# Will this change to a Trainium2 kernel pass its check?

The kernel runs 3 model parts in a row (falcon, hunyuan, whisper) on the 8 cores of one Trainium2 chip. It is written with Tile and Bass and kept as a source tree under src/, which a build step joins into one file. The check builds it, runs it in the instruction-level simulator with the race detector on, and compares the outputs with a reference. The source before the change passes.

## The change

~~~diff
--- a/src/hunyuan/ahead.py
+++ b/src/hunyuan/ahead.py
@@ -83,7 +83,7 @@
         k.stream.section("w_o", [k.wo.loads()])
     def w_cq():
         k.wcq = square(k, "w_cq", rows_apart)
-        k.stream.section("w_cq", [k.wcq.loads()[:3]])
+        k.stream.section("w_cq", [k.wcq.loads()])
     def w_mod2():
         k.wm2, plan_m2 = plan_wmod(k, "wmod2", 22 * 128, 11 * 128)
         k.stream.section("w_mod2", [plan_m2])
@@ -93,7 +93,7 @@
     for name, size, emit, free in (
         ("text", 4.0, text, [f.down_pe[3, 2]]), ("w_o", 4.0, w_o, []),
         ("own_rows", 0.3, lambda: load_own_rows(k, k.nc.sync), [settled]), ("w_mod2", 0.5, w_mod2, [f.added[3]]),
-        ("w_cq", 2.2, w_cq, [*turned, f.down_pe[3, 0]]),
+        ("w_cq", 4.0, w_cq, [*turned, f.down_pe[3, 0]]),
     ):
         last = ops[name] = f.load("h_" + name, size, emit, [last, *free], prio=61)
     return ops["text"]
--- a/src/hunyuan/plan.py
+++ b/src/hunyuan/plan.py
@@ -39,10 +39,9 @@
     self_attention(k, second, lambda: turn_vectors(k))
 def load_w_co(k, store):
     k.stream.after_arrival("w_co", [], k.mixg[1][:])
-    k.stream.section("w_cq_rest", [k.wcq.loads()[3:]])
     store()
     k.wco = square(k, "w_co", rows_apart)
-    k.stream.section("w_co", [k.wco.loads()[:3]])
+    k.stream.section("w_co", [k.wco.loads()])
 def to_x1(k):
     nc = k.nc
     nc.scalar.preload_act_table_set("natural_log_exp_and_others")
@@ -86,7 +85,7 @@
     pt.append(cross_turn(k, 0, p[0]))
     wm345, plan_m345 = plan_wmod(k, "wmod345", 33 * 128, 33 * 128)
     k.wup = Weight(k, "w_up", rows_apart(k.ins["w_up"]), KT, HID, 3)
-    k.stream.after_arrival("wm345", [*plan_m345, *k.wco.loads()[3:], *k.wup.loads()], k.Vall[:])
+    k.stream.after_arrival("wm345", [*plan_m345, *k.wup.loads()], k.Vall[:])
     p.append(cross_scores(k, 2))
     cross_values(k, 0, pt[0])
     cq_norm(k, 3, q2[3])
@@ -98,14 +97,14 @@
     turn_mix2(k, 0, 5)
     cross_values(k, 2, pt[2])
     pt.append(cross_turn(k, 3, p[3]))
-    part345 = k.keep("part345", [128, 33])
-    mod_matvec(k, wm345, k.cols, part345[:])
-    k.exchange.broadcast(k.m345[:], part345[:], "sent", repeat="R p t -> S p R t")
     accs = [k.bank("coacc", [128, 4, OWN], F32) for _ in range(3)]
     co_part(k, accs, 0, 5)
     load_next()
     cross_values(k, 3, pt[3])
     turn_mix2(k, 5, 8)
+    part345 = k.keep("part345", [128, 33])
+    mod_matvec(k, wm345, k.cols, part345[:])
+    k.exchange.broadcast(k.m345[:], part345[:], "sent", repeat="R p t -> S p R t")
     co_part(k, accs, 5, 8)
     turn_mix2(k, 8, KT)
     warm_pe(k, 1, 4)
--- a/src/whisper/loads.py
+++ b/src/whisper/loads.py
@@ -20,9 +20,9 @@
     w_o = [Load(k.w_oO, [(k.w_oO[:, 0::2], wo[0:128]), (k.w_oO[:, 1::2], wo[192:320])])]
     w_o += [Load(k.w_oC, [(k.w_oC[:].rearrange("p q c -> p (q c)"), mid)])]
     w_qkv = [w.load(0) for w in k.w_qkv]
-    k.rest = [k.w_ck.loads(), w_o, load_frames(k, range(AHEAD, NF)), k.w_cq.loads() + k.w_cv.loads()]
+    k.rest = [w_o, load_frames(k, range(AHEAD, NF)), k.w_cq.loads() + k.w_cv.loads()]
     k.first += [load.tile[:] for load in [*w_qkv, *k.w_ck.loads(), *k.w_cq.loads(), *k.w_cv.loads()]]
-    k.stream.section("whisper", [vectors(k), w_qkv])
+    k.stream.section("whisper", [vectors(k), w_qkv, k.w_ck.loads()])
 def load_rest(k):
     k.stream.section("whisper_rest", k.rest)
     k.first += [tile[:] for tile in (k.w_oO, *k.mem.values())]
~~~

## Review

The change itself moves loads of w_cq, w_co and w_ck into earlier sections and moves the wm345 matvec. In which order does src/hunyuan/plan.py emit the sections of Hunyuan's loads, and where does wco get its tiles?

~~~text
$ cat -n src/hunyuan/plan.py | sed -n '1,80p'
1	from src.common.base import ACTF, ALU, BF, F32, block
2	from src.common.evacuate import spread
3	from src.common.exchange import Block
4	from src.common.handover import Rows
5	from src.common.weights import Weight, rows_apart
6	from src.hunyuan.attention import self_attention
7	from src.hunyuan.config import D, E, H, HALF, HID, HT, KT, M_TXT, NT, OWN, SL
8	from src.hunyuan.context import warm_pe
9	from src.hunyuan.cross import (
10	    alloc_cross, co_part, cq_group, cq_norm, cross_scores, cross_turn, cross_values, text_share, turn_mix2,
11	)
12	from src.hunyuan.ffn import alloc_ffn, prepare_up, up_first, up_second
13	from src.hunyuan.mod import mod_finish, mod_matvec, plan_wmod
14	from src.hunyuan.norm2 import centre, deviation, own_gate, residual_rows
15	from src.hunyuan.oproj import o_group, residual_base, square, turn_mix
16	from src.hunyuan.qkv import plan_wqkv
17	from src.hunyuan.vectors import plan_early_vectors, turn_vectors
18	def plan_first(k):
19	    k.wm01, plan_m01 = plan_wmod(k, "wmod01", 0, 22 * 128, pieces=2)
20	    vectors = plan_early_vectors(k)
21	    plan = [vectors[0:2], plan_m01[0:1], plan_m01[1:2], plan_m01[2:], vectors[2:], plan_wqkv(k)]
22	    return 3.0, lambda: k.stream.section("hunyuan", plan)
23	def take_rows(k, outbuf, stored):
24	    k.x = [outbuf[t // 2].view(D, 4 * (t % 2), 4) for t in range(NT)]
25	    k.x_stored = stored
26	def open_first(k, outbuf):
27	    k.Kall = k.keep("Kall", [128, 8, 2, M_TXT], BF, "early")
28	    k.Vall = k.keep("Vall", [128, 8, 2, 2, E + 1], BF, "early")
29	    k.mixg = [k.keep(f"mixg{hf}", [HALF, 8, SL], BF, "early") for hf in range(2)]
30	    k.m2, k.m345 = (k.keep(f"mall{n}", [128, 8, n]) for n in (11, 33))
31	    k.exchange.open(Block([k.m2, k.Kall, k.Vall, *k.mixg, outbuf], 7))
32	def to_self_attention(k):
33	    k.cols = [block(j) for j in range(33)]
34	    part2 = k.keep("part2", [128, 11])
35	    def second():
36	        mod_matvec(k, k.wm2, k.cols[0:KT], part2[:])
37	        k.exchange.broadcast(k.m2[:], part2[:], "sent", repeat="R p t -> S p R t")
38	        text_share(k)
39	    self_attention(k, second, lambda: turn_vectors(k))
40	def load_w_co(k, store):
41	    k.stream.after_arrival("w_co", [], k.mixg[1][:])
42	    k.stream.section("w_cq_rest", [k.wcq.loads()[3:]])
43	    store()
44	    k.wco = square(k, "w_co", rows_apart)
45	    k.stream.section("w_co", [k.wco.loads()[:3]])
46	def to_x1(k):
47	    nc = k.nc
48	    nc.scalar.preload_act_table_set("natural_log_exp_and_others")
49	    k.xpT = k.keep("xpT", [128, KT, OWN])
50	    k.x1T = k.keep("x1T", [128, KT, OWN], F32, "early")
51	    k.x1b = k.keep("x1b", [128, KT, OWN], BF, "early")
52	    k.mixT = k.keep("mixT", [128, KT, OWN], BF, "early")
53	    k.u = k.ring("u", [128, 4, OWN], F32, 2, "early")
54	    mod_finish(k, k.m2[:], k.modT[:, 0:KT], k.vecT[:, 0:KT])
55	    residual_base(k)
56	    warm_pe(k, 9, 7)
57	    turn_mix(k, 0)
58	    turn_mix(k, 1)
59	    for g in range(0, KT, 4):
60	        o_group(k, g)
61	def to_x2(k, load_next):
62	    nc = k.nc
63	    k.rstd = k.keep("rstd", [128, OWN])
64	    k.qc = k.at("qc", [E, H, OWN], BF)
65	    k.cT = k.at("cT", [128, 2, KT, HALF], BF)
66	    k.x2rows = k.at("x2rows", [OWN, D], BF)
67	    k.rall = k.at("rall", [128, 8, OWN], F32)
68	    k.x2tok = k.at("x2tok", [128, NT, SL], BF)
69	    k.cAll = [k.at("cAll", [128, 8, KT, HALF], BF, plus=8448 * hf) for hf in range(2)]
70	    k.recv = [k.at("recv0", [128, 8, SL], BF)]
71	    k.outg = [Rows(k.at("outg0", [128, 8, SL], BF))]
72	    k.exchange.open(Block([k.m345, *k.cAll, k.rall, k.x2tok, k.recv[0], k.outg[0]], 9))
73	    k.x2T = k.xpT
74	    alloc_cross(k)
75	    q2 = [cq_group(k, 0)]
76	    b0 = k.vcol["b_co"]
77	    nc.vector.tensor_tensor(k.x1T[:], k.x1T[:], spread(k.vecT[:, b0:b0 + KT], OWN), ALU.add)
78	    q2.append(cq_group(k, 1))
79	    cq_norm(k, 0, q2[0])
80	    q2.append(cq_group(k, 2))
~~~

plan.py imports Weight and rows_apart from src/common/weights.py. How many loads does loads() return for a weight, and does each call allocate tiles or only name them?

~~~text
$ cat -n src/common/weights.py | sed -n '1,70p'
1	from src.common.base import BF, P
2	from src.common.stream import Load
3	from src.common.tensor import chain
4	def rows_apart(src):
5	    return src.rearrange("(t p) c -> p t c", p=P)
6	def rows_along(src, n):
7	    return src.rearrange("(p t) c -> p t c", t=n)
8	class Weight:
9	    def __init__(self, k, key, src, n, cols, per=None, whole=False, plus=0, name=None, frame=None):
10	        self.n, self.cols, self.per = n, cols, per or n
11	        self.src = src if callable(src) else lambda t0, m: src[:, t0 : t0 + m, :]
12	        def place(t0, m):
13	            if key in k.memory.places:
14	                return k.at(key, [P, m, cols], BF, name, plus + 2 * cols * t0)
15	            return k.keep(name or key, [P, m, cols], BF, frame)
16	        one, self.chunks = place(0, n) if whole else None, []
17	        for t0 in range(0, n, self.per):
18	            m = min(self.per, n - t0)
19	            tile = one if whole else place(t0, m)
20	            self.chunks.append((tile, tile[:, t0 : t0 + m, :] if whole else tile[:], t0, m))
21	    def row(self, t):
22	        _, part, t0, _ = self.chunks[t // self.per]
23	        return part[:, t - t0, :]
24	    def load(self, i, queue=None, cols=None):
25	        tile, part, t0, m = self.chunks[i]
26	        if cols is None:
27	            return Load(tile, [(part, self.src(t0, m))], queue)
28	        return Load(tile, [(part[:, :, cols], self.src(t0, m)[:, :, cols])], queue)
29	    def loads(self, split=1):
30	        if split == 1:
31	            return [self.load(i) for i in range(len(self.chunks))]
32	        width = self.cols // split
33	        ranges = [slice(lo, lo + width) for lo in range(0, self.cols, width)]
34	        return [self.load(i, cols=cols) for i in range(len(self.chunks)) for cols in ranges]
35	    def _ends(self, ts, last):
36	        return dict(first=ts[0] == 0, last=ts[-1] == self.n - 1 if last is None else last)
37	    def stationary(self, nc, out, act, cols=slice(None), ts=None, last=None):
38	        ts = ts or range(self.n)
39	        return chain(nc, out, [(self.row(t)[:, cols], act(t)) for t in ts], **self._ends(ts, last))
40	    def moving(self, nc, out, act, cols=slice(None), ts=None, last=None):
41	        ts = ts or range(self.n)
42	        return chain(nc, out, [(act(t), self.row(t)[:, cols]) for t in ts], **self._ends(ts, last))
~~~

loads() returns one load per chunk; place() takes a fixed place when the key is in k.memory.places, otherwise k.keep. Where are the places of w_cq, w_co, wm345, w_up and w_o set?

~~~text
$ grep -rnE 'w_cq|w_co\b|wmod345|wmod2|w_up|"w_o"|places|def square|def at\b|def keep|def ahead' src
src/hunyuan/config.py:19:        "w_up": cols, "b_up": vec, "w_down": rows,
src/hunyuan/plan.py:40:def load_w_co(k, store):
src/hunyuan/plan.py:41:    k.stream.after_arrival("w_co", [], k.mixg[1][:])
src/hunyuan/plan.py:42:    k.stream.section("w_cq_rest", [k.wcq.loads()[3:]])
src/hunyuan/plan.py:44:    k.wco = square(k, "w_co", rows_apart)
src/hunyuan/plan.py:45:    k.stream.section("w_co", [k.wco.loads()[:3]])
src/hunyuan/plan.py:87:    wm345, plan_m345 = plan_wmod(k, "wmod345", 33 * 128, 33 * 128)
src/hunyuan/plan.py:88:    k.wup = Weight(k, "w_up", rows_apart(k.ins["w_up"]), KT, HID, 3)
src/hunyuan/ahead.py:82:        k.wo = square(k, "w_o", lambda src: rows_along(src, KT))
src/hunyuan/ahead.py:83:        k.stream.section("w_o", [k.wo.loads()])
src/hunyuan/ahead.py:84:    def w_cq():
src/hunyuan/ahead.py:85:        k.wcq = square(k, "w_cq", rows_apart)
src/hunyuan/ahead.py:86:        k.stream.section("w_cq", [k.wcq.loads()[:3]])
src/hunyuan/ahead.py:88:        k.wm2, plan_m2 = plan_wmod(k, "wmod2", 22 * 128, 11 * 128)
src/hunyuan/ahead.py:94:        ("text", 4.0, text, [f.down_pe[3, 2]]), ("w_o", 4.0, w_o, []),
src/hunyuan/ahead.py:96:        ("w_cq", 2.2, w_cq, [*turned, f.down_pe[3, 0]]),
src/hunyuan/oproj.py:9:def square(k, name, order):
src/whisper/cross_attn.py:11:    k.w_cq.moving(nc, rows[:], lambda a: k.lnB[:, a, 0:2], last=False)
src/whisper/cross_attn.py:30:    k.w_cq.moving(nc, ps[:], lambda a: k.X1[:, a, :])
src/whisper/config.py:15:    for n in ("w_q", "w_k", "w_v", "w_o", "w_cq", "w_co", "w_up"):
src/whisper/mlp.py:13:        k.w_up.stationary(nc, k.upgb_ps[:, m, :], lambda a: k.lnB[:, a, 2:4], slice(m, None, NM), last=False)
src/whisper/mlp.py:46:        k.w_up.stationary(nc, ups[m][:], lambda a: k.X2[:, a, :], slice(m, None, NM))
src/whisper/loads.py:17:    k.w_cq = weight(k, "w_cq", CW, frame=early)
src/whisper/loads.py:18:    wo = ins["w_o"][:, :].rearrange("(i r) c -> r i c", r=320)
src/whisper/loads.py:19:    mid = ins["w_o"][:, :].rearrange("(i r) c -> i r c", r=320)[:, 128:192].rearrange("i (s q) c -> i s (q c)", q=2)
src/whisper/loads.py:23:    k.rest = [k.w_ck.loads(), w_o, load_frames(k, range(AHEAD, NF)), k.w_cq.loads() + k.w_cv.loads()]
src/whisper/loads.py:24:    k.first += [load.tile[:] for load in [*w_qkv, *k.w_ck.loads(), *k.w_cq.loads(), *k.w_cv.loads()]]
src/whisper/loads.py:45:    wco = k.ins["w_co"][:, :].rearrange("(i r) c -> r i c", r=320)
src/whisper/loads.py:46:    k.w_up = weight(k, "w_up", UP, 2, whole=True)
src/whisper/loads.py:50:    return co + k.w_up.loads() + k.w_down.loads()
src/whisper/context.py:13:    def ahead(self, name, shape, dtype):
src/whisper/context.py:17:def keep_warm(k, n, bank):
src/schedule.py:16:    def ahead(*args):
src/schedule.py:23:    hunyuan.load_w_co(h, lambda: falcon.store_last(f))
src/common/arena.py:45:    def __init__(self, arena, places, kept, banks, **frames):
src/common/arena.py:46:        self.arena, self.places, self.banks = arena, places, banks
src/common/arena.py:50:    def at(self, key, shape, dtype, name=None, plus=0):
src/common/arena.py:51:        return self.arena.tile(name or key, shape, dtype, self.places[key] + plus)
src/common/arena.py:52:    def keep(self, name, shape, dtype, frame=None):
src/common/arena.py:59:        if key in self.places:
(72 lines in all)
~~~

That grep showed 39 of 72 lines: keep at src/common/arena.py line 52, square at src/hunyuan/oproj.py line 9; the table of places was not among them. What do at and keep do about an older tile in the same bytes?

~~~text
$ cat -n src/common/arena.py | sed -n '1,80p'
1	from src.common.base import bytes_of
2	from src.common.layout import END
3	BANK = 2048
4	class Arena:
5	    def __init__(self, tc, stack):
6	        self.sbuf = stack.enter_context(tc.sbuf_pool(name="arena", bufs=1))
7	        self.psum = stack.enter_context(tc.psum_pool(name="banks", bufs=1))
8	        self.serial = 0
9	    def _name(self, name):
10	        self.serial += 1
11	        return f"{name}_{self.serial}"
12	    def tile(self, name, shape, dtype, offset):
13	        assert offset + bytes_of(shape, dtype) <= END, (name, shape, offset)
14	        return self.sbuf.tile(list(shape), dtype, name=self._name(name), offset=offset)
15	    def bank(self, name, shape, dtype, bank):
16	        return self.psum.tile(list(shape), dtype, name=self._name(name), offset=BANK * bank)
17	class Frame:
18	    def __init__(self, arena, spans):
19	        self.arena, self.spans = arena, [list(span) for span in spans]
20	    def take(self, size):
21	        for span in self.spans:
22	            if span[0] + size <= span[1]:
23	                span[0] += size
24	                return span[0] - size
25	        raise MemoryError(f"{size} bytes, left: {self.spans}")
26	    def tile(self, name, shape, dtype):
27	        return self.arena.tile(name, shape, dtype, self.take(bytes_of(shape, dtype)))
28	class Ring:
29	    def __init__(self, arena, name, shape, dtype, offset=0, n=1, banks=None):
30	        self.arena, self.name, self.shape, self.dtype = arena, name, shape, dtype
31	        self.offset, self.banks, self.turn = offset, banks, 0
32	        self.n = n if banks is None else len(banks)
33	    def next(self):
34	        k, self.turn = self.turn % self.n, self.turn + 1
35	        if self.banks is not None:
36	            return self.arena.bank(self.name, self.shape, self.dtype, self.banks[k])
37	        return self.arena.tile(self.name, self.shape, self.dtype, self.offset + k * bytes_of(self.shape, self.dtype))
38	class Turns:
39	    def __init__(self, tiles):
40	        self.tiles, self.turn = tiles, 0
41	    def next(self):
42	        self.turn += 1
43	        return self.tiles[(self.turn - 1) % len(self.tiles)]
44	class Memory:
45	    def __init__(self, arena, places, kept, banks, **frames):
46	        self.arena, self.places, self.banks = arena, places, banks
47	        self.kept = Frame(arena, kept)
48	        self.frames = {name: Frame(arena, spans) for name, spans in frames.items()}
49	        self.taken = dict.fromkeys(banks, 0)
50	    def at(self, key, shape, dtype, name=None, plus=0):
51	        return self.arena.tile(name or key, shape, dtype, self.places[key] + plus)
52	    def keep(self, name, shape, dtype, frame=None):
53	        return self.frame(frame).tile(name, shape, dtype)
54	    def frame(self, name):
55	        return self.kept if name is None else self.frames[name]
56	    def ring(self, key, shape, dtype, n=1, frame=None):
57	        if key in self.banks:
58	            return Ring(self.arena, key, shape, dtype, banks=self.banks[key])
59	        if key in self.places:
60	            return Ring(self.arena, key, shape, dtype, self.places[key], n)
61	        return Ring(self.arena, key, shape, dtype, self.frame(frame).take(n * bytes_of(shape, dtype)), n)
62	    def bank(self, key, shape, dtype, at=None, name=None):
63	        if at is None:
64	            banks = self.banks[key]
65	            at = banks[self.taken[key] % len(banks)]
66	            self.taken[key] += 1
67	        return self.arena.bank(name or key, shape, dtype, at)
~~~

Arena.tile passes an explicit offset to an SBUF pool and Arena.bank one to a PSUM pool, and END comes from src/common/layout.py. What does src/hunyuan/oproj.py do in square, and how are w_co, w_cq and w_o chunked?

~~~text
$ cat -n src/hunyuan/oproj.py | sed -n '1,70p'
1	import concourse.bass as bass
2	from src.common.base import ALU, BF, F32, block
3	from src.common.evacuate import ACT, DVE, copy, spread
4	from src.common.ordering import scoped
5	from src.common.stream import Load
6	from src.common.tensor import turn
7	from src.common.weights import Weight
8	from src.hunyuan.config import D, HALF, KT, NT, OWN
9	def square(k, name, order):
10	    return Weight(k, name, order(k.ins[name]), KT, D, 2)
11	@scoped
12	def load_own_rows(k, queue):
13	    src = k.x_stored.rearrange("(t s j) n -> t s j n", s=8, j=16)
14	    k.xown = k.keep("xown", [OWN, D], BF, "early")
15	    own = bass.ds(k.core.on(queue), 1)
16	    rows = [(k.xown[16 * t:16 * t + 16, :], src[t, own, :, 0:D].rearrange("o j n -> (o j) n")) for t in range(NT)]
17	    k.stream.plain(Load(k.xown, rows, queue))
18	@scoped
19	def residual_base(k):
20	    nc = k.nc
21	    k.gb = k.keep("gb", [128, KT])
22	    nc.vector.tensor_tensor(k.gb[:], k.modT[:, 0:KT], k.vecT[:, k.vcol["b_o"]:k.vcol["b_o"] + KT], ALU.mult)
23	    for m0, m1 in ((0, 6), (6, KT)):
24	        tp = k.bank("xot", [128, 8, OWN], BF)
25	        turn(nc, [(tp[:, m - m0, :], k.xown[:, block(m)]) for m in range(m0, m1)], k.ident)
26	        nc.vector.tensor_tensor(k.xpT[:, m0:m1, :], tp[:, 0:m1 - m0, :], spread(k.gb[:, m0:m1], OWN), ALU.add)
27	@scoped
28	def turn_mix(k, hf):
29	    nc = k.nc
30	    tp = k.bank("mxt", [128, KT, HALF], BF)
31	    mg = k.mixg[hf][:].rearrange("p r f -> p (r f)")
32	    turn(nc, [(tp[:, t, :], mg[:, t::KT]) for t in range(KT)], k.ident)
33	    copy(nc, (ACT, DVE)[hf], k.mixT[:, :, HALF * hf:HALF * hf + HALF], tp[:])
34	@scoped
35	def o_group(k, g):
36	    nc = k.nc
37	    n = min(4, KT - g)
38	    acc = k.bank("acc", [128, 4, OWN], F32)
39	    for mm in range(n):
40	        cols = block(g + mm)
41	        k.wo.stationary(nc, acc[:, mm, :], lambda kt: k.mixT[:, kt, :], cols)
42	    u = k.u.next()
43	    nc.vector.tensor_tensor(u[:, 0:n, :], acc[:, 0:n, :], spread(k.modT[:, g:g + n], OWN), ALU.mult)
44	    nc.vector.tensor_tensor(k.x1T[:, g:g + n, :], u[:, 0:n, :], k.xpT[:, g:g + n, :], ALU.add)
45	    copy(nc, ACT, k.x1b[:, g:g + n, :], k.x1T[:, g:g + n, :])
~~~

square makes chunks of 2 of the KT rows, so slices [:3] and [3:] of loads() split one weight by chunk. src/common/layout.py was named by the arena. Which offsets does it give to w_cq, w_co, w_o, wmod345, w_up and to the tiles around them?

~~~text
$ cat -n src/common/layout.py | sed -n '1,80p'
1	KB = 1024
2	END = 207 * KB + 512
3	SHARED = (209920, END)
4	FALCON = dict(
5	    w_up0=0, w_up1=16 * KB,
6	    x_late=0,
7	    h_in=16 * KB,
8	    w_o=32 * KB,
9	    mix_in=48 * KB,
10	    outbuf=32 * KB,
11	    own=76 * KB,
12	    h2=64 * KB,
13	    x2=80 * KB,
14	    mix_src=88 * KB,
15	    x=92 * KB, xn=100 * KB, h=108 * KB, w_qkv=124 * KB, v=148 * KB, ka=153 * KB, qa=161 * KB, pt=169 * KB,
16	    mix=181 * KB, junk=182 * KB,
17	    w_up2=92 * KB, w_up3=108 * KB, w_down1=124 * KB, w_down2=140 * KB, recv=156 * KB, part=168 * KB,
18	    rest=181 * KB,
19	)
20	FALCON_KEPT = [(189 * KB, SHARED[0])]
21	FALCON_BANKS = dict(acc=(0, 1), s0=(2,), s1=(3,), st=(4,), pv=(6, 7))
22	R4 = 0
23	R0 = R4 + 24640
24	R5 = R0 + 32768
25	E1 = R5 + 13824
26	R2 = E1 + 21440
27	R1 = R2 + 34144
28	R3 = R1 + 30976
29	E2 = R3 + 16896
30	E3 = E2 + 23904
31	HUNYUAN = dict(
32	    wmod01=R2, bm01r=R2 + 11264, wqkv=R2 + 16896, bqkvr=R2 + 28512, cond=R2 + 29568, hrows=R2 + 29920,
33	    bqkv=R2 - 1056, sq=R2 - 1568, ss=R2 - 1184, hT=R2, zn=R2 + 30048, wmod2=R3 + 9856, z=R3 + 5632,
34	    w_o=R1, w_cq=R0, w_co=R2, qT=R4, kT=R4 + 3072, V=R4 + 6144, pt=R4 + 8288, mix=R4 + 22112,
35	    memx=R3, wckv=R5 + 8192,
36	    wmod345=R0, p=R4, cpt=R4 + 4096, mix2=R4 + 7168, mix2T=R4 + 9984, q2=R4 + 12096, x2b=R4 + 13632, csq=R4 + 15744,
37	    qc=R5, cT=R5 + 3072, x2rows=R5 + 5184, rall=R5 + 8000, x2tok=R5 + 11072, cAll=R3,
38	    w_up=R1, part=R1 + 16896, w_down=R0, gate=R0 + 16896, hid=R0 + 22528,
39	    t4=R4, o=R4 + 5632, xb=R4 + 7168, u3=R4 + 17856, recv0=R1 + 25344, outg0=R1 + 28160, recv=R2, outg=R2 + 16896,
40	)
41	EARLY = [(E1, R2 - 1568), (E2, E3)]
42	HUNYUAN_KEPT = [(E3, SHARED[0])]
43	HUNYUAN_BANKS = dict(
44	    condT=(5,), modps=(6, 7, 3), b01ps=(5,), bqkvps=(6,), turnh=(4,), turnv=(0,),
45	    tp=(4, 5, 6, 7),
46	    se=(0, 1, 2, 0, 1, 5), s=(0, 1), st=(2, 4), row=(7,), pv=(6,),
47	    xot=(1, 2), mxt=(3,), acc=(0, 1, 2),
48	    cacc=(0, 1), cs=(3, 4, 7, 3, 0, 1, 4, 7), css=(2,), ctp=(5,), cpv=(6,), m2t=(2,), coacc=(0, 1, 7),
49	    mean=(3,), var=(4,), gps=(6,), bps=(5,), xps=(6, 7),
50	    up=(0, 1, 2, 3, 4, 5), dn=(6, 7, 6, 0, 1, 2) + (0, 1) * 6,
51	)
52	WHISPER = dict(
53	    mem0=R2, mem1=R2 + 2560, mem2=R2 + 5120,
54	    memT=R1, w_up=R0, w_down=R2, w_coO=R0 + 22528, w_coC=R0 + 25088,
55	)
56	WHISPER_EARLY = [(E1, R2), (E2, E3), (R4 + 9280, R4 + 17856)]
57	WHISPER_BESIDE = [(R3, E2), (R1 + 7680, R1 + 16896), (R5, R5 + 11072), (R4 + 17856, R0), (R0 + 31744, R5),
58	                  (R0 + 16896, R0 + 22528), (R2 + 16896, R2 + 19712)]
59	WHISPER_BEHIND = [(R1 + 16896, R1 + 25344), (R0 + 26368, R0 + 31744), (R0 + 12800, R0 + 16896), (R4, R4 + 9280),
60	                  (R2 + 12800, R2 + 16896), (R2 + 19712, R1)]
61	WHISPER_KEPT = WHISPER_BESIDE + WHISPER_BEHIND
62	WHISPER_BANKS = dict(
63	    lnA=(5,), hT=(7, 5), b_qkv=(2,), xres=(3,), qk=(6,), v=(7,),
64	    qkT=(5,), qkcT=(7,), s=(6, 5, 7), sPT=(6,), smix=(5,),
65	    ahead=(2, 0, 1), memT=(0, 1), kv=(2, 3, 4), kv_late=(6, 7),
66	    x=(5, 6), gram=(7,),
67	    cqrows=(0,), cqgb=(5,), cq=(7,), cqT=(7,), cqcT=(5,),
68	    cs=(0, 3), PT=(0, 3, 1, 4), norm=(0,), co=(2,), coc=(5,),
69	    upgb=(4,), x2t=(7,), up=(0, 1, 2, 3, 4), dn=(7, 5, 0), ln3=(6,), red=(4,),
70	)
71	def _apart(what, spans):
72	    spans = sorted(spans)
73	    for (_, end), (start, _) in zip(spans, spans[1:]):
74	        assert end <= start, (what, end, start)
75	def _of(places, **sizes):
76	    return [(places[key], places[key] + size) for key, size in sizes.items()]
77	def check():
78	    for kept in (FALCON_KEPT, HUNYUAN_KEPT + EARLY, WHISPER_KEPT + WHISPER_EARLY):
79	        _apart("spans of a layer", kept + [SHARED])
80	    down = _of(FALCON, w_up0=32 * KB, outbuf=32 * KB, h2=12 * KB, own=3 * KB, x2=8 * KB, w_down1=32 * KB,
~~~

layout.py puts w_cq at R0 = 0 + 24640, w_co at R2, w_up and w_o at R1, wmod345 at R0, and Falcon's outbuf at 32 KB inside w_cq's span. What does src/schedule.py, which holds load_w_co at line 23, order between Falcon's last store, the Hunyuan phases and Whisper's first loads?

~~~text
$ cat -n src/schedule.py | sed -n '1,60p'
1	from src.common.exchange import Block
2	from src.falcon import plan as falcon
3	from src.falcon.context import Falcon
4	from src.falcon.down import gather_last
5	from src.hunyuan import plan as hunyuan
6	from src.hunyuan.ahead import plan_ahead, receive
7	from src.hunyuan.context import Hunyuan
8	from src.hunyuan.ffn import Down
9	from src.whisper import plan as whisper
10	from src.whisper.context import Whisper
11	from src.whisper.frames import AHEAD, load_ahead, turn_ahead
12	from src.whisper.loads import load_first as load_whisper
13	def run(program):
14	    f, h, w = Falcon(program), Hunyuan(program), Whisper(program)
15	    falcon.up_to_gelu(f)
16	    def ahead(*args):
17	        hunyuan.take_rows(h, f.outbuf, f.out)
18	        return plan_ahead(h, *args)
19	    falcon.down_and_out(f, lambda: receive(h), lambda: hunyuan.plan_first(h), ahead)
20	    hunyuan.open_first(h, f.outbuf[3])
21	    gather_last(f)
22	    hunyuan.to_self_attention(h)
23	    hunyuan.load_w_co(h, lambda: falcon.store_last(f))
24	    hunyuan.to_x1(h)
25	    hunyuan.to_x2(h, lambda: load_ahead(w))
26	    pieces = [lambda: turn_ahead(w, 0), lambda: [turn_ahead(w, f) for f in range(1, AHEAD)]]
27	    down = Down(h)
28	    hunyuan.ffn_up(h, down, pieces, load_next=lambda: load_whisper(w))
29	    tiles = [*hunyuan.down_tiles(h), *whisper.receive_tiles(w)]
30	    program.exchange.open(Block(tiles, 11 + 20))
31	    whisper.take_rows(w, h.outg[0])
32	    whisper.start(w)
33	    whisper.to_x1(w, down)
34	    whisper.to_cross_mix(w, down)
35	    whisper.to_output(w)
~~~

schedule.py runs gather_last after open_first(h, f.outbuf[3]), then self-attention, then load_w_co with store_last. Open hazard: chunks 3 to 5 of w_cq cover other bytes of outbuf than chunks 0 to 2. What are outbuf's size and parts in src/falcon/down.py?

~~~text
$ cat -n src/falcon/down.py | sed -n '1,80p'
1	from concourse import bass
2	from src.common.base import ALU, BF, F32, P
3	from src.common.evacuate import ACT
4	from src.common.exchange import Move
5	from src.common.handover import Rows
6	from src.common.layout import KB
7	from src.common.planner import Later, act_us, dve_us, mm_us
8	from src.common.topology import ALL_ENGINES, FAR_ENGINES, NEAR_ENGINES, xor_index
9	from src.common.weights import Weight, rows_apart
10	from src.falcon.config import DC, KF, NS
11	def plan_load_w_down(k, i, deps, prio, pace=None):
12	    def cols_of_peer(t, n):
13	        cols = bass.ds(xor_index(k.core.on(k.nc.sync) % 4, i) * DC, DC)
14	        return rows_apart(k.ins["w_down"][t * P : (t + n) * P, cols])
15	    key = ("w_up1", "w_down1", "w_down2", "w_up0")[i]
16	    k.w_down[i] = w = Weight(k, key, cols_of_peer, KF, DC, 4, whole=True, name=f"w_down{i}")
17	    plain = lambda part: lambda: k.stream.plain(w.load(part))
18	    k.ready_down[i] = [k.load(f"w_down{i}.{part}", 0.5, plain(part), deps, prio=prio, pace=pace) for part in range(4)]
19	def _matmuls(k, s, i, acc, f0=0, count=KF):
20	    hid = lambda f: k.hid[s][:, f, :]
21	    return k.w_down[i].moving(k.nc, acc.opened()[:], hid, ts=range(f0, f0 + count))
22	def _plan_own(k, s, bank, rest, waits):
23	    nc, tag = k.nc, f"down{s}"
24	    acc = Later(lambda: k.acc(bank, (P, DC), name="down"))
25	    def step(f0):
26	        pe = lambda: _matmuls(k, s, 0, acc, f0, 4)
27	        return f"{tag}.0.{f0}", mm_us(DC, 4), pe, [k.hid_ready[s][f0 // 4], k.ready_down[0][f0 // 4]]
28	    first, k.down_pe[s, 0] = k.plan.accumulate(bank, [step(f0) for f0 in range(0, KF, 4)], 50 + s, scope=tag)
29	    op, done, last = k.ops(tag), k.own[s], k.down_pe[s, 0]
30	    if s < NS - 1:
31	        final = lambda: nc.vector.tensor_tensor(done[:], acc[:], rest[:], ALU.add)
32	        return op(f"{tag}.final", {"dve": (0.1 + dve_us(DC), final)}, [last, *waits], 5, closes=[first])
33	    add = lambda: nc.vector.tensor_tensor(rest[:], acc[:], rest[:], ALU.add)
34	    added = op(f"{tag}.own", {"dve": (0.1 + dve_us(DC), add)}, [last, k.down_base[s]], 5, closes=[first])
35	    final = lambda: nc.vector.tensor_copy(done[:], rest[:])
36	    return op(f"{tag}.final", {"dve": (dve_us(DC), final)}, [added, *waits], 60)
37	def _plan_for_peer(k, s, i, bank, rest, waits):
38	    nc, tag = k.nc, f"down{s}"
39	    op, name = k.ops(tag), f"{tag}.{i}"
40	    acc = Later(lambda: k.acc(bank, (P, DC), name="down"))
41	    part = k.at("part", [P, DC], BF, f"part{s}_{i}", plus=(3 * s + i - 1) * DC * 2)
42	    def section():
43	        in_ = acc.open()[:]
44	        reads = [k.hid[s][:], k.w_down[i].chunks[0][0][:]]
45	        k.drain.run(f"down{s}_{i}", reads, [(lambda: _matmuls(k, s, i, acc), acc[:], ACT, part[:], part[:], in_)])
46	    k.down_pe[s, i] = a = op(name, {"pe": (mm_us(DC, KF), section)}, [*k.hid_ready[s], *k.ready_down[i]], 50 + s, opens=bank)
47	    b = op(name + ".copy", {"act": (act_us(DC), lambda: None)}, [a], 9, closes=[a])
48	    def plan(rank):
49	        return [Move.of(ALL_ENGINES if i == 1 else NEAR_ENGINES, part[:], [(rank ^ i, k.recv[s][:, i - 1, :])])]
50	    lag = 3.0 if s < NS - 1 else 16.0
51	    k.copied[s, i] = b
52	    c = k.send(name + ".send", lambda: k.exchange.deliver(plan, "all", [k.recv[s][:, i - 1, :]]), [b], 8, lag)
53	    add = lambda: nc.vector.tensor_tensor(rest[:], rest[:], k.recv[s][:, i - 1, :], ALU.add)
54	    return op(name + ".add", {"dve": (dve_us(DC), add)}, [c, *waits], 50 + s)
55	def plan_down(k, s):
56	    nc, tag = k.nc, f"down{s}"
57	    rest = k.at("rest", [P, DC], F32, f"rest{s}", plus=s * 2 * KB)
58	    add = lambda: nc.vector.tensor_tensor(rest[:], k.x2[s][:], k.b_down[:], ALU.add)
59	    k.down_base[s] = got = k.ops(tag)(f"{tag}.base", {"dve": (0.6, add)}, [k.hid_ready[s][0]], 50 + s)
60	    for i, bank in ((1, "acc"), (2, "s0"), (3, "acc")):
61	        k.added[s] = got = _plan_for_peer(k, s, i, bank, rest, [got])
62	    return _plan_own(k, s, "s1", rest, [got])
63	def make_outbuf(k):
64	    k.outbuf = [Rows(k.at("outbuf", [P, 8, DC], BF, f"outbuf{s}", plus=8 * s * KB)) for s in range(NS)]
65	    k.own = [k.at("own", [P, DC], BF, f"own{s}", plus=s * KB) for s in range(NS - 1)] + [k.outbuf[NS - 1][:, 0, :]]
66	    k.nc.vector.memset(k.outbuf[NS - 1][:], 0.0)
67	def plan_gather(k, s, ready):
68	    gather = lambda: k.outbuf[s].share(k.exchange, k.own[s][:], "all")
69	    k.here[s] = k.send(f"gather{s}", gather, [ready], 5, (10.0, 11.0, 8.0)[s])
70	def gather_last(k):
71	    lanes = lambda rank, _: ALL_ENGINES if rank < 4 else FAR_ENGINES
72	    with k.nc.named_scope("gather3"):
73	        k.outbuf[NS - 1].to_rank0(k.exchange, k.own[NS - 1][:], lanes, group="sent")
74	def store_ops(k, s):
75	    def store(g):
76	        row = (2 * s + g) * P
77	        return lambda: k.outbuf[s].store(k.nc.sync, k.out[row : row + P, :], 4 * g, 4)
78	    return [store(g) for g in range(2)]
79	def plan_store(k, s):
80	    ops = enumerate(store_ops(k, s))
~~~

down.py puts outbuf block s at 32 KB + 8s KB, so w_cq, 24640 + 30976 = 55616, ends below block 3 at 57344. Which bytes does load_ahead, now ahead of the matvec, allocate in src/whisper/frames.py?

~~~text
$ cat -n src/whisper/frames.py | sed -n '1,60p'
1	from src.common.base import BF
2	from src.common.evacuate import ACT, copy
3	from src.common.ordering import scoped
4	from src.common.stream import Load
5	from src.common.tensor import turn
6	from src.whisper.config import D, NF, NK
7	AHEAD = 3
8	def load_frames(k, fs):
9	    rows = k.ins["mem"][:, :].rearrange("(f p) d -> p f d", p=128)
10	    return [Load(k.mem[f], [(k.mem[f][:], rows[:, f])]) for f in fs]
11	def load_ahead(k):
12	    k.mem = {f: k.at(f"mem{f}", [128, D], BF) for f in range(AHEAD)}
13	    k.memT = {}
14	    k.stream.section("mem", [load_frames(k, range(AHEAD))])
15	def turn_frames(k, f, half, ps):
16	    k.last = turn(k.nc, [(ps[:, a, :], k.mem[f][:, 5 * half + a :: NK]) for a in range(5)], k.ident)
17	    return k.memT[f][:, 5 * half : 5 * half + 5, :]
18	@scoped
19	def turn_ahead(k, f):
20	    k.memT[f] = k.keep(f"memT{f}", [128, NK, 128], BF, "early")
21	    for half in range(2):
22	        ps = k.bank("ahead", [128, 5, 128], BF)
23	        copy(k.nc, ACT, turn_frames(k, f, half, ps), ps[:])
24	def alloc_frames(k):
25	    for f in range(AHEAD, NF):
26	        k.memT[f] = k.at("memT", [128, NK, 128], BF, f"memT{f}", plus=2560 * (f - AHEAD))
~~~

load_ahead places mem0 to mem2 at R2 to R2 + 7680, none of them in wmod345's R0 span; it does overlie w_co's first two chunks. New hazard: layout.py gives modps banks (6, 7, 3) and coacc (0, 1, 7), and the matvec now follows co_part(0, 5). Which modps banks does each mod_matvec take, who else calls it, and which rows of w_co does co_part(0, 5) read?

~~~text
$ grep -rnE 'mod_matvec|matvec_steps|"modps"|k\.wco\b|k\.wcq\b|"coacc"|def hold|hold\(|exchange\.broadcast|m345|memx|w_ck\b' src
src/hunyuan/cross.py:12:    k.memx = k.at("memx", [128, 2, D_TXT], BF)
src/hunyuan/cross.py:15:        Load(k.memx, [(k.memx[:], k.ins["mem"].rearrange("(t p) n -> p t n", p=128))]),
src/hunyuan/cross.py:16:        Load(k.wckv, [(k.wckv[:, i, :, :], rows_along(k.ins[n], 8)) for i, n in enumerate(("w_ck", "w_cv"))]),
src/hunyuan/cross.py:19:    mem = lambda kk: [k.memx[:, i, 4 * g + kk::8] for i in range(2)]
src/hunyuan/cross.py:41:    k.exchange.broadcast(k.Kall[0:E], k.kc[0:E], "sent", repeat="R p h k -> S p R h k")
src/hunyuan/cross.py:42:    k.exchange.broadcast(k.Vall[:], k.vc[:], "sent", repeat="R p t h e -> S p R t h e")
src/hunyuan/cross.py:67:                w, opens = k.wcq.row(kt)[:, c0:c0 + m], i == 0 and kt == 0
src/hunyuan/cross.py:131:                w, opens = k.wco.row(kt)[:, block(g + mm)], mm == 0 and kt == 0
src/hunyuan/config.py:18:        "w_ck": cols, "w_cv": cols, "b_ck": vec, "b_cv": vec,
src/hunyuan/norm2.py:50:    k.exchange.broadcast(k.x2tok[:], k.x2rows[:], "sent", rearrange="R (t j) (S n) -> S (R j) t n", sizes={"j": 16, "n": SL})
src/hunyuan/plan.py:13:from src.hunyuan.mod import mod_finish, mod_matvec, plan_wmod
src/hunyuan/plan.py:30:    k.m2, k.m345 = (k.keep(f"mall{n}", [128, 8, n]) for n in (11, 33))
src/hunyuan/plan.py:36:        mod_matvec(k, k.wm2, k.cols[0:KT], part2[:])
src/hunyuan/plan.py:37:        k.exchange.broadcast(k.m2[:], part2[:], "sent", repeat="R p t -> S p R t")
src/hunyuan/plan.py:42:    k.stream.section("w_cq_rest", [k.wcq.loads()[3:]])
src/hunyuan/plan.py:44:    k.wco = square(k, "w_co", rows_apart)
src/hunyuan/plan.py:45:    k.stream.section("w_co", [k.wco.loads()[:3]])
src/hunyuan/plan.py:72:    k.exchange.open(Block([k.m345, *k.cAll, k.rall, k.x2tok, k.recv[0], k.outg[0]], 9))
src/hunyuan/plan.py:87:    wm345, plan_m345 = plan_wmod(k, "wmod345", 33 * 128, 33 * 128)
src/hunyuan/plan.py:89:    k.stream.after_arrival("wm345", [*plan_m345, *k.wco.loads()[3:], *k.wup.loads()], k.Vall[:])
src/hunyuan/plan.py:102:    mod_matvec(k, wm345, k.cols, part345[:])
src/hunyuan/plan.py:103:    k.exchange.broadcast(k.m345[:], part345[:], "sent", repeat="R p t -> S p R t")
src/hunyuan/plan.py:104:    accs = [k.bank("coacc", [128, 4, OWN], F32) for _ in range(3)]
src/hunyuan/plan.py:118:        k.exchange.broadcast(k.cAll[0][:, :, k0:k1, :], k.cT[:, 0, k0:k1, :], "sent", repeat="R p m t -> S p R m t")
src/hunyuan/plan.py:120:    k.exchange.broadcast(k.rall[:], k.rstd[:], "sent", repeat="R p t -> S p R t")
src/hunyuan/plan.py:121:    k.exchange.broadcast(k.cAll[1][:], k.cT[:, 1, :, :], "sent", repeat="R p m t -> S p R m t")
src/hunyuan/plan.py:126:    mod_finish(k, k.m345[:, :, 0:2 * KT], k.modT[:, KT:3 * KT], k.vecT[:, KT:3 * KT])
src/hunyuan/plan.py:128:    mod_finish(k, k.m345[:, :, 2 * KT:3 * KT], k.modT[:, 3 * KT:4 * KT], k.vecT[:, 3 * KT:4 * KT])
src/hunyuan/mod.py:39:def matvec_steps(k, pieces, cols, part):
src/hunyuan/mod.py:42:        ps.append(k.bank("modps", [128, len(pieces) * n, 2], F32))
src/hunyuan/mod.py:51:def mod_matvec(k, pieces, cols, part):
src/hunyuan/mod.py:52:    for _, _, emit in matvec_steps(k, pieces, cols, part):
src/hunyuan/attention.py:64:        k.exchange.broadcast(k.mixg[hf][:], k.units[2 * hf]["mix"][:], "sent", alone=hf == 1,
src/hunyuan/ffn.py:66:                k.exchange.broadcast(k.recv[tt][:], part[:], "down" if tt else "sent", **how)
src/hunyuan/ffn.py:80:                hold(nc.sync, r[:])
src/hunyuan/ahead.py:9:from src.hunyuan.mod import matvec_steps, mod_finish, plan_wmod, silu_steps
src/hunyuan/ahead.py:34:    matvec = matvec_steps(k, k.wm01, [slice(t, D, KT) for t in range(KT)], part01[:])
src/hunyuan/ahead.py:36:    gather = lambda: k.exchange.broadcast(k.m01[:], part01[:], "all", repeat="R p t -> S p R t")
src/hunyuan/ahead.py:85:        k.wcq = square(k, "w_cq", rows_apart)
src/hunyuan/ahead.py:86:        k.stream.section("w_cq", [k.wcq.loads()[:3]])
(60 lines in all)
~~~

The list has three matvecs, ahead.py line 34 and plan.py lines 36 and 102, so modps banks come as 6, 7 and then 3; the co_part row range was not shown. What do cross_scores, cross_values, turn_mix2 and co_part read and in which banks, in src/hunyuan/cross.py from line 57?

~~~text
$ cat -n src/hunyuan/cross.py | sed -n '57,136p'
57	def cq_group(k, g):
58	    nc = k.nc
59	    acc = k.cacc.next()
60	    split = 8 if g == 0 else KT
61	    slots = []
62	    for k0, k1 in ((0, split), (split, KT)):
63	        for i in range(4):
64	            c0 = E * (4 * g + i)
65	            m = min(128, D - c0)
66	            for kt in range(k0, k1):
67	                w, opens = k.wcq.row(kt)[:, c0:c0 + m], i == 0 and kt == 0
68	                slots.append((acc[0:m, i, :], w, k.x1b[:, kt, :], opens, kt == KT - 1))
69	    accumulate(nc, slots)
70	    hs = slice(4 * g, 4 * g + 4)
71	    nc.vector.tensor_tensor(k.qc[0:E, hs, :], acc[0:E, :, :], spread(k.headT[:, 4 + 4 * g:8 + 4 * g], OWN), ALU.add)
72	    q2 = k.q2.next()
73	    nc.scalar.activation(q2[:], k.qc[0:E, hs, :], ACTF.Square)
74	    return q2
75	@scoped
76	def cq_norm(k, g, q2):
77	    nc = k.nc
78	    hs = slice(4 * g, 4 * g + 4)
79	    ss = k.bank("css", [OWN, 4], F32)
80	    for i in range(4):
81	        nc.tensor.matmul(ss[:, i:i + 1], q2[:, i, :], k.ones[0:E, 0:1], start=True, stop=True)
82	    rsqrt_act(nc, k.rq[:, hs], ss[:], 1.0 / E, k.eps)
83	@scoped
84	def cross_scores(k, g):
85	    nc = k.nc
86	    neg = k.cneg.next()
87	    sc = []
88	    for i in range(0, 4, 2):
89	        s = k.csps.next()
90	        for j in range(2):
91	            h = 4 * g + i + j
92	            nc.tensor.matmul(s[:, j, :], k.qc[0:E, h, :], k.Kall[0:E, h // 2, h % 2, :], start=True, stop=True)
93	        row_max(nc, neg[:, i:i + 2], s[:], negate=True)
94	        sc.append(s)
95	    nc.vector.tensor_tensor(neg[:], neg[:], k.rq[:, 4 * g:4 * g + 4], ALU.mult)
96	    p = k.p.next()
97	    for i in range(4):
98	        h = 4 * g + i
99	        exp_rows(nc, p[:, i, :], sc[i // 2][:, i % 2, :], neg[:, i:i + 1], k.rq[:, h:h + 1])
100	    return p
101	@scoped
102	def cross_turn(k, g, p):
103	    nc = k.nc
104	    tp = k.bank("ctp", [128, 8, OWN], BF)
105	    turn(nc, [(tp[:, 2 * i + j, :], p[:, i, block(j)]) for i in range(4) for j in range(2)], k.ident)
106	    pt = k.cpt.next()
107	    copy(nc, DVE, pt[:], tp[:])
108	    return pt
109	@scoped
110	def cross_values(k, g, pt):
111	    nc = k.nc
112	    pv = k.bank("cpv", [OWN, 4, E + 1], F32)
113	    for i in range(4):
114	        h = 4 * g + i
115	        chain(nc, pv[:, i, :], [(pt[:, 2 * i + j, :], k.Vall[:, h // 2, j, h % 2, :]) for j in range(2)])
116	    divide_by_sums(nc, k.mix2[:, 4 * g:4 * g + 4, :], pv, k.crec.next()[:])
117	@scoped
118	def turn_mix2(k, m0, m1):
119	    nc = k.nc
120	    m2 = k.mix2[:].rearrange("p h e -> p (h e)")
121	    tp = k.bank("m2t", [128, 8, OWN], BF)
122	    turn(nc, [(tp[:, m - m0, :], m2[:, block(m)]) for m in range(m0, m1)], k.ident)
123	    copy(nc, DVE, k.mix2T[:, m0:m1, :], tp[:, 0:m1 - m0, :])
124	@scoped
125	def co_part(k, accs, k0, k1):
126	    for g in range(0, KT, 4):
127	        n = min(4, KT - g)
128	        slots = []
129	        for mm in range(n):
130	            for kt in range(k0, k1):
131	                w, opens = k.wco.row(kt)[:, block(g + mm)], mm == 0 and kt == 0
132	                slots.append((accs[g // 4][:, mm, :], w, k.mix2T[:, kt, :], opens, kt == KT - 1))
133	        accumulate(k.nc, slots)
134	        if k1 == KT:
135	            co_finish(k, accs[g // 4], g, n)
136	def co_finish(k, acc, g, n):
~~~

cross.py line 131 reads row kt of w_co, so co_part(0, 5) reads chunks 0 to 2, and bank 3 of the moved matvec is not coacc's. Open: w_co chunks 3 to 5, R2 + 16896 to R2 + 30976, overlie wqkv, bqkvr, cond and hrows. Who reads those, and is any of them read after load_w_co?

~~~text
$ grep -rnE 'k\.wqkv|bqkvr|k\.cond\b|k\.hrows|qkv_matmul\(|qk_turn\(|head_vector_steps\(|bias_steps\(|early_vector_steps\(|store_last' src
src/hunyuan/vectors.py:9:    k.cond = k.at("cond", [1, SL], BF)
src/hunyuan/vectors.py:11:    k.bqkvr = k.at("bqkvr", [1, 3 * SL], BF)
src/hunyuan/vectors.py:12:    k.hrows = k.at("hrows", [20, E], BF)
src/hunyuan/vectors.py:13:    heads = [(k.hrows[i:i + 1, :], rows_of(ins[n])) for i, n in enumerate(("g_qn", "g_kn", "g_cqn", "g_ckn"))]
src/hunyuan/vectors.py:14:    heads.append((k.hrows[4:20, :], ins["b_cq"].rearrange("(h e) -> h e", e=E)))
src/hunyuan/vectors.py:16:        Load(k.cond, [(k.cond[:], ins["cond"][:, :])]),
src/hunyuan/vectors.py:18:        side_by_side(k, k.bqkvr, ("b_q", "b_k", "b_v"), SL),
src/hunyuan/vectors.py:19:        Load(k.hrows, heads),
src/hunyuan/vectors.py:21:def early_vector_steps(k):
src/hunyuan/vectors.py:34:def bias_steps(k):
src/hunyuan/vectors.py:41:            spread_row(nc, ps[0][:, i, 0:c1 - c0], k.ones, k.bqkvr[:, c0:c1])
src/hunyuan/vectors.py:51:def head_vector_steps(k):
src/hunyuan/vectors.py:57:        turn(nc, [(ps[0][0:E, 0:20], k.hrows[:])], k.ident)
src/hunyuan/mod.py:15:        to_column(nc, c[0][:, 0:1], k.cond[0:1, 0:128], k.ones)
src/hunyuan/mod.py:16:        to_column(nc, c[0][0:48, 1:2], k.cond[0:1, 128:SL], k.ones)
src/hunyuan/ahead.py:38:    vectors = at_once("vectors", early_vector_steps(k), [share], 50.4)
src/hunyuan/ahead.py:39:    heads = at_once("heads", head_vector_steps(k), [vectors], 50.4)
src/hunyuan/ahead.py:40:    bias = at_once("bias", bias_steps(k), [heads], 50.4)
src/hunyuan/ahead.py:114:            qkv_matmul(k, tt, qk.open(), vv.open())
src/hunyuan/ahead.py:127:        e = at("turn", "pe", 0.3, lambda tq=tq, cell=cell: qk_turn(k, cell["zn"], tq.open()), [d], 52, opens="tp")
src/hunyuan/qkv.py:42:    k.wqkv = [Weight(k, "wqkv", rows_along(k.ins[name], KT), KT, SL, plus=3872 * i) for i, name in names]
src/hunyuan/qkv.py:43:    return [w.load(0) for w in k.wqkv]
src/hunyuan/qkv.py:44:def qkv_matmul(k, tt, qk, vv):
src/hunyuan/qkv.py:47:        accumulate(k.nc, [(qk[:, i, :], lhs, k.wqkv[i].row(kt), i == 0 and kt == 0, kt == KT - 1) for i in range(2)])
src/hunyuan/qkv.py:48:        k.nc.tensor.matmul(vv[:], lhs, k.wqkv[2].row(kt), start=kt == 0, stop=kt == KT - 1)
src/hunyuan/qkv.py:53:def qk_turn(k, zn, tq):
src/schedule.py:23:    hunyuan.load_w_co(h, lambda: falcon.store_last(f))
src/common/layout.py:32:    wmod01=R2, bm01r=R2 + 11264, wqkv=R2 + 16896, bqkvr=R2 + 28512, cond=R2 + 29568, hrows=R2 + 29920,
src/common/layout.py:82:    first = _of(HUNYUAN, wmod01=11264, bm01r=5632, wqkv=11616, bqkvr=1056, cond=352, hrows=192, bqkv=1056, sq=384, ss=128)
src/falcon/plan.py:62:def store_last(k):
~~~

The grep shows those R2 tiles placed, loaded and read in vectors.py, mod.py, qkv.py and ahead.py, which schedule.py runs ahead of load_w_co. No hazard opened by the lines read came out as firing; store_last's body was not opened. Does the check of the changed kernel agree?

## Verdict

1. The change loads w_cq, w_co and w_ck whole in earlier sections and moves the wm345 matvec and m345 broadcast behind load_ahead, cross_values(3) and turn_mix2(5, 8).
2. Tile places are unchanged: square places every chunk where it did.
3. w_cq ends at 24640 + 30976 = 55616, below outbuf block 3 at 57344. The op still depends on turned and down_pe[3, 0]; store_last's body was not read.
4. w_co chunks 3 to 5 overlie wqkv, bqkvr, cond and hrows, whose readers in vectors.py, mod.py, qkv.py and ahead.py are traced before load_w_co.
5. Weightiest: PSUM. coacc takes 0, 1, 7 and stays open across the matvec. modps takes 6, 7, 3 for its three calls, so wm345 gets 3; cpv has 6 and m2t has 2.
6. Bytes: mem0 to mem2 overlie w_co chunks 0 and 1 after co_part(0, 5), not wmod345 at R0.
7. No cycle was found; passing is likely.

Forecast: passes.

## The check

~~~text
tile_stack_falcon_hunyuan_whisper.py: 52 modules, 3558 lines
Relative error of output 0 in the simulator: 4.741e-03
Relative error of output 1 in the simulator: 5.486e-03
Relative error of output 2 in the simulator: 7.070e-03
1 passed
~~~

## What the pass rests on

The changed kernel passed, with relative errors of 4.741e-03, 5.486e-03 and 7.070e-03. Safety rests likely on the third bank of modps, 3, which keeps the moved matvec out of coacc's 0, 1 and 7. What do the docs say about tiles placed with offset= on shared bytes and about their release?

~~~text
$ grep -rnE 'offset=|tile slot|released at|last use|use after release|after it was released' docs/trainium-docs/programming-models/02-tile.md
(library or docs, not printed)
~~~

The grep pointed to docs/trainium-docs/programming-models/02-tile.md, lines 48 to 65: a tile's first write waits for the last use of tiles written earlier on its bytes. So a shared bank would make the matvec wait for coacc's last use. Does that wait follow traced order, and can it close a cycle?

~~~text
$ cat -n docs/trainium-docs/programming-models/02-tile.md | sed -n '46,78p'
(library or docs, not printed)
~~~

Whether a coacc bank shared with the matvec would fail stays open here. The done count of the six-load sections weighs more. What does the detector in lib/ say when mixed DMA increments meet one wait?

~~~text
$ grep -rnE 'SemaphoreRace|class RaceCondition' lib/concourse
(library or docs, not printed)
~~~

The grep pointed to lib/concourse/race_detector.pyi, lines 41 and 42: SemaphoreRace is a kind of RaceCondition; no rule on mixed increments was shown. Do the docs say what happens if a done value lies below the increments that the body makes?

~~~text
$ grep -rnE 'cover the whole body|below the|more increments|total increments|do not cover|partial value|SemaphoreRace|lower value|smaller value' docs/trainium-docs/programming-models/02-tile.md
(library or docs, not printed)
~~~

Line 330 of 02-tile.md allows done values that leave part of a body uncovered, so a low value is not plainly refused; the detector's rule on it was not shown. stream.py line 20 sets 16 per DMA, hence 96 for the six loads of w_cq or w_co. What happens if those two sections report 48?

stream.py line 20 counts 16 for each part of each load, so w_cq and w_co, now six loads on one semaphore, are finished at 96 and every reader of a chunk waits for all six. With the old value of 48, kept for these two sections alone, any mixture of the six loads' increments can meet the wait while some chunk is still in flight. The reader in cq_group or co_part then has no order after its own chunk's load, and the race detector should likely report a SemaphoreRace or another race on a w_cq or w_co tile.

~~~diff
--- a/src/common/stream.py
+++ b/src/common/stream.py
@@ -17,7 +17,7 @@
         return self.ring[(self.turn - 1) % RING]
     def section(self, name, plan):
         nc, sems = self.nc, [self._sem() for _ in plan]
-        total = [16 * sum(len(load.parts) for load in group) for group in plan]
+        total = [48 if name in ("w_cq", "w_co") else 16 * sum(len(load.parts) for load in group) for group in plan]
         done = {(sem, n): [load.tile for load in group] for sem, n, group in zip(sems, total, plan)}
         assert len({sem.num for sem, _ in done}) == len(done), "a section takes more semaphores than the ring has"
         with nc.named_scope("load_" + name), self.tc.tile_critical(name="load_" + name, done=done):
~~~

The build likely accepts the lower value and the simulated run stops with a SemaphoreRace or RaceCondition at the wait of w_cq's reader, because increments of six loads can meet 48.

~~~text
tile_stack_falcon_hunyuan_whisper.py: 52 modules, 3558 lines
E   AssertionError: tile_critical(done=...) (traced at src/common/stream.py:23): the body adds 96 to Sem118 (stream17), but done= lists 48
1 failed
~~~

## Why

The changed kernel passed. Line 20 of src/common/stream.py computes each done count from the parts of the section's own loads, 16 for each, so the count follows when w_cq and w_co grow to six loads on one semaphore each: 96. The try bears this out: with 48 written in for these two sections, the check failed at tile_critical, because the body adds 96 to Sem118 (stream17) while done= lists 48. The runs do not isolate the tile places in layout.py or bank 3 of the moved wm345 matvec.

The try slipped where line 330 of 02-tile.md was taken to leave a low done value unrefused; the mismatch itself was refused, and no race was reported.

In these runs, done counts computed from each section's own loads held, and a fixed 48 against 96 added did not.

Read before the verdict: src/hunyuan/plan.py:1-80, src/common/weights.py:1-70, src/common/arena.py:1-80, src/hunyuan/oproj.py:1-70, src/common/layout.py:1-80, src/schedule.py:1-60, src/falcon/down.py:1-80, src/whisper/frames.py:1-60, src/hunyuan/cross.py:57-136.
